# Will this change to a Trainium2 kernel pass its check?

The kernel runs 3 model parts in a row (ditxl, bertb, codegen350) on the 8 cores of one Trainium2 chip. It is written with Tile and Bass and kept as a source tree under src/, which a build step joins into one file. The check builds it, runs it in the instruction-level simulator with the race detector on, and compares the outputs with a reference. The source before the change passes.

## The change

~~~diff
--- a/src/bertb/config.py
+++ b/src/bertb/config.py
@@ -9,5 +9,5 @@
 B_V, B_O, G_A, B_A, B_DOWN, G_M, B_M, B_Q, B_K = 0, 6, 12, 18, 24, 30, 36, 42, 44
 C_GA, C_BA, C_UP, C_DOWN, ROWS = 46, 54, 62, 66, 74
 BROWS, WQKV, WO = 18, 20, 23
-WUP, WDN = (26, 27, 28, 29), (30, 32, 33, 34)
+WUP, WDN = (25, 26, 27, 28), (30, 32, 33, 34)
 
--- a/src/codegen350/config.py
+++ b/src/codegen350/config.py
@@ -5,5 +5,5 @@
 EPS = 1e-5
 PIECE = 24
 GROUP = 8
-KEYS = (31, 35, 24, 25)
+KEYS = (31, 35, 24, 29)
 
--- a/src/common/attn.py
+++ b/src/common/attn.py
@@ -96,7 +96,7 @@
     dve.reciprocal(a.rec[:], o[:, :, a.e : a.e + 1]).then_inc(s.at_mix, 1)
     dve.wait_ge(s.at_mix, a.b["mix"] + 2 * h + 1)
     dve.tensor_mul(a.mix[:, :, a.e * h : a.e * h + a.e], o[:, :, : a.e], a.rec[:].to_broadcast([128, n, a.e])).then_inc(s.at_mix, 1)
-def second_half(k, a, extra={}):
+def second_half(k, a, first=None, second=None):
     n = a.n
     row(k, a, 0, 1)
     empty_row(k, a, 0, 1, k.act)
@@ -105,7 +105,6 @@
         maximum(k, a, 1, i)
         t_tile(k, a, 0, i)
         exp(k, a, 0, i)
-        extra.get(i, lambda: None)()
         if i:
             pv(k, a, 0, i - 1)
     row(k, a, 1, 0)
@@ -113,9 +112,13 @@
     pv(k, a, 0, n - 1)
     row(k, a, 1, 1)
     empty_row(k, a, 1, 1, k.dve)
+    if first:
+        first()
     for i in range(n):
         t_tile(k, a, 1, i)
         exp(k, a, 1, i)
+        if i == 1 and second:
+            second()
         if i:
             pv(k, a, 1, i - 1)
         else:
--- a/src/ditxl/heads.py
+++ b/src/ditxl/heads.py
@@ -8,7 +8,7 @@
 def run(k):
     a, s, pe = heads(k), k.s, k.pe
     tile = lambda i: (attn.s_tile(k, a, 0, i), attn.maximum(k, a, 0, i))
-    bank = a.o_banks[1]
+    b0, b1 = a.o_banks
     qkv.tokens(k)
     columns.columns(k, 4)
     qkv.turn(k, 0)
@@ -28,6 +28,5 @@
     attn.row(k, a, 0, 0)
     attn.empty_row(k, a, 0, 0, k.act)
     pe.wait_ge(s.qv_act, 2)
-    attn.second_half(k, a, {
-        0: lambda: mod.second_sums(k, bank), 1: lambda: (mod.second_rest(k, bank), columns.second_biases(k)), 3: lambda: mod.second_rows(k, bank)})
+    attn.second_half(k, a, lambda: (mod.second_sums(k, b1), mod.second_rest(k, b1)), lambda: (columns.second_biases(k), mod.second_rows(k, b0)))
 
--- a/src/ditxl/load.py
+++ b/src/ditxl/load.py
@@ -7,11 +7,13 @@
     act.dma_start(t.d_cond[1:2, :16], g("cond")[:, 128:144]).then_inc(k.s.rows_m, 16)
     act.dma_start(t.d_rows1[:], g("b_mod")[0 : 2 * c.D].rearrange("(n p) -> n p", p=128)).then_inc(k.s.rows_1, 16)
 def short_rows(k):
-    t, g = k.t, lambda n: k.ins["ditxl_" + n].rearrange("(k p) n -> p k n", p=128)
-    for engine, x, i, n, sem in ((k.act, 3, 0, "q", k.s.w_q), (k.pool, 5, 2, "v", k.s.w_v)):
-        load = c.X[x]
-        engine.wait_ge(k.ring[load % RING], 16 * (load // RING + 1))
-        engine.dma_start(t.d_wqkv[:, i], g("w_" + n)).then_inc(sem, 16)
+    t, g, x = k.t, lambda n: k.ins["ditxl_" + n].rearrange("(k p) n -> p k n", p=128), c.X[3]
+    k.act.wait_ge(k.ring[x % RING], 16 * (x // RING + 1))
+    k.act.dma_start(t.d_wqkv[:, 0], g("w_q")).then_inc(k.s.w_q, 16)
+def late_rows(k):
+    g = k.ins["ditxl_w_v"].rearrange("(k p) n -> p k n", p=128)
+    k.pool.wait_ge(k.s.x_m1, 16)
+    k.pool.dma_start(k.t.d_wqkv[:, 2], g).then_inc(k.s.w_v, 16)
 def rows(k):
     t, sp, g = k.t, k.sp, lambda n: k.ins["ditxl_" + n]
     sp.wait_ge(k.s.su_pool, 2)
@@ -31,6 +33,7 @@
     x, wm, one = g("x").rearrange("(p j) d -> p j d", j=c.NT), g("w_mod"), 128 * c.M1
     tile = lambda j: (t.d_x[:, j, :], x[:, j, :])
     issue(k, c.X[0], [tile(0), tile(1), (t.d_wm1[:], wm[0:128, :one]), (t.d_wm1b[:], wm[128:144, :one]), tile(2), tile(3), tile(4), tile(5)])
+    k.sp.wait_ge(k.s.x_m1, 16)
     issue(k, c.WK, [(t.d_wqkv[:, 1], g("w_k").rearrange("(k p) n -> p k n", p=128))])
 def second(k):
     t, g = k.t, lambda n: k.ins["ditxl_" + n]
--- a/src/ditxl/mod.py
+++ b/src/ditxl/mod.py
@@ -81,11 +81,11 @@
     rest(k, k.bank(bank), k.t.d_wm2b, c.M2, c.WM2 + 1, k.t.d_m2, 4)
 def second_rows(k, bank):
     t = k.t
+    k.pe.wait_ge(k.s.at_mix, 2)
     rows(k, k.bank(bank), c.M2, t.d_m2, t.d_m2r, 4, 7)
     exchange.gather(k, t.d_m2a[:], t.d_m2r[:], k.s.x_m2, "R b f -> S b R f")
 def second_total(k, bank):
     t, s, dve = k.t, k.s, k.dve
-    k.pe.wait_ge(s.at_mix, 2)
     total(k, bank, c.M2, t.d_m2a, s.x_m2, 7)
     b = t.d_cols
     dve.wait_ge(s.md_pe, 7)
--- a/src/ditxl/out.py
+++ b/src/ditxl/out.py
@@ -14,6 +14,5 @@
         act.copy(t.d_out[:, u, 128 * f0 : 128 * (f0 + n)], ps[:, : 128 * n]).then_inc(s.ro_act, 1)
     h = c.HALVES[u]
     k.pool.wait_ge(s.ro_act, 2 * u + 2)
-    k.pool.wait_ge(s.x_hand_c, exchange.RECV)
     exchange.to_rank0(k, lambda r: k.y0[384 * h + c.L * r : 384 * h + c.L * (r + 1), :], t.d_out[:, u, :], (s.x_y0_0, s.x_y0_1)[u], s.sent0, s.own0)
 
--- a/src/schedule.py
+++ b/src/schedule.py
@@ -18,6 +18,7 @@
     load.short_rows(k)
     columns.first_biases(k, 6)
     mod.first(k, 7)
+    load.late_rows(k)
 def start(k):
     k.act.preload_act_table_set("exp_and_others")
     setup.constants(k)
@@ -35,18 +36,15 @@
     bqkv.columns(k, 4)
     oproj.project(k, 0), oproj.ln2_start(k, 0), oproj.ln2_end(k, 0), oproj.send_h2(k, 0)
     oproj.project(k, 1)
-    keys.turns(k, 0, (1, 2, 3))
-    keys.turned(k, k.pe, 3)
     up.up(k, 0)
     oproj.ln2_start(k, 1)
     up.up(k, 1)
-    oproj.ln2_end(k, 1)
+    oproj.ln2_end(k, 1), oproj.send_h2(k, 1)
     k.act.preload_act_table(ACT.Gelu_apprx_tanh)
     up.up(k, 2)
     bqkv.fixed(k)
     down.residual(k, 0)
     down.down(k, 0, 0, 6)
-    oproj.send_h2(k, 1)
     down.down(k, 0, 6, 9)
     down.total(k, 0, 0), bqkv.hand_over(k, 0)
     down.total(k, 0, 1), bqkv.hand_over(k, 1)
@@ -58,6 +56,9 @@
     bheads.run(k, lambda: (down.total(k, 0, 2), boproj.residual(k)))
     boproj.send_mix(k, 8)
     up.late(k, 3, 1)
+    k.pe.wait_ge(k.s.at_mix, 8)
+    keys.turns(k, 0, (0, 4, 5))
+    keys.turned(k, k.pe, 3)
     boproj.project(k)
     up.late(k, 4, 2)
     boproj.ln_start(k)
@@ -76,10 +77,10 @@
     ff.ln_start(k)
     down.down(k, 1, 0, 2)
     ff.ln_end(k)
-    down.down(k, 1, 2, 3)
     cqkv.hand_over(k)
+    k.pool.wait_ge(k.s.x_hand_c, exchange.RECV)
     out.rows(k, 0)
-    down.down(k, 1, 3, 7)
+    down.down(k, 1, 2, 7)
     rot.rotation(k, 5)
     k.pe.wait_ge(k.s.bd_act, 5)
     k.pe.wait_ge(k.s.ro_act, 1)
--- a/src/stream_order.py
+++ b/src/stream_order.py
@@ -10,17 +10,17 @@
     b.rows(k)
     b.first(k)
     g.rows(k)
-    g.keys(k, 2), g.keys(k, 3)
+    g.keys(k, 2)
     wait(s.x_mix0, RECV)
     b.up(k, 0)
     wait(s.at_pv, 2)
     wait(s.x_h2_02, RECV)
-    b.up(k, 1), b.up(k, 2)
+    b.up(k, 1)
     wait(s.x_hand1, RECV)
     wait(s.op_pe, 10)
-    b.up(k, 3), b.down(k, 0), g.keys(k, 0), b.down(k, 1)
+    b.up(k, 2), b.up(k, 3), g.keys(k, 3), b.down(k, 0), g.keys(k, 0)
     wait(s.x_bmix, RECV)
-    b.down(k, 2)
+    b.down(k, 1), b.down(k, 2)
     wait(s.rd_pe, 3)
     b.down(k, 3)
     wait(s.bo_pe, 3)
~~~

## Review

The diff reorders calls in src/schedule.py and moves loads and modulation work to other places in the program. Which calls stand before and after each moved one in src/schedule.py, and which banks are passed to them?

~~~text
$ cat -n src/schedule.py | sed -n '1,80p'
1	from concourse import mybir
2	from src.bertb import ff, qkv as bqkv
3	from src.bertb import heads as bheads
4	from src.bertb import oproj as boproj
5	from src.bertb import out as bout
6	from src.codegen350 import ff as cff
7	from src.codegen350 import keys, rot, scores
8	from src.codegen350 import qkv as cqkv
9	from src import stream_order as stream
10	from src.codegen350.load import COUNTS
11	from src.plan import FIRST, LOADED, SECOND, SUM
12	from src.common import exchange, setup
13	from src.common.warm import warm
14	from src.ditxl import columns, down, heads, ln1, load, mod, oproj, out, own, qkv, up
15	BF, ACT = mybir.dt.bfloat16, mybir.ActivationFunctionType
16	def first_vectors(k):
17	    mod.silu(k)
18	    load.short_rows(k)
19	    columns.first_biases(k, 6)
20	    mod.first(k, 7)
21	def start(k):
22	    k.act.preload_act_table_set("exp_and_others")
23	    setup.constants(k)
24	    load.early(k)
25	    qkv.fixed(k)
26	    mod.cond(k, 7)
27	    k.act.preload_act_table_set("natural_log_exp_and_others")
28	    ln1.ln1(k, lambda: first_vectors(k), lambda: mod.first_total(k, 7))
29	    mod.apply_first(k)
30	def ditxl(k):
31	    heads.run(k)
32	    oproj.send_mix(k)
33	    mod.second_total(k, 4)
34	    own.own_rows(k, 4)
35	    bqkv.columns(k, 4)
36	    oproj.project(k, 0), oproj.ln2_start(k, 0), oproj.ln2_end(k, 0), oproj.send_h2(k, 0)
37	    oproj.project(k, 1)
38	    keys.turns(k, 0, (1, 2, 3))
39	    keys.turned(k, k.pe, 3)
40	    up.up(k, 0)
41	    oproj.ln2_start(k, 1)
42	    up.up(k, 1)
43	    oproj.ln2_end(k, 1)
44	    k.act.preload_act_table(ACT.Gelu_apprx_tanh)
45	    up.up(k, 2)
46	    bqkv.fixed(k)
47	    down.residual(k, 0)
48	    down.down(k, 0, 0, 6)
49	    oproj.send_h2(k, 1)
50	    down.down(k, 0, 6, 9)
51	    down.total(k, 0, 0), bqkv.hand_over(k, 0)
52	    down.total(k, 0, 1), bqkv.hand_over(k, 1)
53	    for m in range(3):
54	        up.late(k, m, m + 1), up.gelu(k, 1, m, m + 1)
55	    k.act.preload_act_table_set("natural_log_exp_and_others")
56	def bertb(k):
57	    bqkv.products(k), bqkv.empty(k)
58	    bheads.run(k, lambda: (down.total(k, 0, 2), boproj.residual(k)))
59	    boproj.send_mix(k, 8)
60	    up.late(k, 3, 1)
61	    boproj.project(k)
62	    up.late(k, 4, 2)
63	    boproj.ln_start(k)
64	    k.pe.wait_ge(k.s.up_act, 8)
65	    keys.turns(k, 3, (3,))
66	    boproj.ln_end(k)
67	    k.act.preload_act_table(ACT.Gelu_apprx_tanh)
68	    up.gelu(k, 1, 3, 1), up.gelu(k, 1, 4, 2)
69	    keys.turned(k, k.pe, 4)
70	    ff.up(k), ff.residual(k)
71	    k.act.preload_act_table_set("natural_log_exp_and_others")
72	    keys.turns(k, 4, (6, 7))
73	    ff.down(k)
74	    rot.ranks(k), rot.masks(k)
75	    keys.turned(k, k.pe, 6)
76	    ff.ln_start(k)
77	    down.down(k, 1, 0, 2)
78	    ff.ln_end(k)
79	    down.down(k, 1, 2, 3)
80	    cqkv.hand_over(k)
~~~

The schedule shows keys.turns at line 38 using banks 1, 2, 3 before up.up, and mod.second_total at line 33 on bank 4 after heads.run. Hazards to settle: the second modulation (banks b1 and b0, at_mix and d_m2 order), W_V load on pool, tiles moved by WUP and KEYS, the ring order in src/stream_order.py, and banks 0, 4, 5 of keys.turns. In src/ditxl/mod.py, how do rows, rest and sums use banks and semaphores?

~~~text
$ cat -n src/ditxl/mod.py | sed -n '1,80p'
1	from src.common import exchange
2	from src.common.kernel import ACT, ALU, BF
3	from src.common.setup import IDENT
4	from src.common.stream import RING
5	from src.ditxl import config as c
6	def cond(k, bank):
7	    t, s = k.t, k.s
8	    k.pe.wait_ge(s.su_pool, IDENT)
9	    k.pe.wait_ge(s.rows_m, 32)
10	    ps = k.bank(bank, dt=BF)[:, :2]
11	    k.pe.transpose(ps, t.d_cond[:], t.ident[:2, :2]).then_inc(s.md_pe, 1)
12	    k.dve.wait_ge(s.md_pe, 1)
13	    k.dve.tensor_copy(t.d_cc[:], ps).then_inc(s.md_dve, 1)
14	    k.act.wait_ge(s.md_dve, 1)
15	    k.act.activation(t.d_th[:], t.d_cc[:], ACT.Tanh, scale=0.5).then_inc(s.md_act, 1)
16	    k.dve.wait_ge(s.md_dve, 1)
17	    k.dve.tensor_scalar(t.d_half[:], t.d_cc[:], 0.5, None, ALU.mult).then_inc(s.md_dve, 1)
18	def silu(k):
19	    t, s = k.t, k.s
20	    k.dve.wait_ge(s.md_dve, 2)
21	    k.dve.wait_ge(s.md_act, 1)
22	    k.dve.scalar_tensor_tensor(t.d_silu[:], t.d_th[:], 1.0, t.d_half[:], ALU.add, ALU.mult).then_inc(s.md_dve, 1)
23	def sums(k, ps, w, blocks, load):
24	    t, s, pe = k.t, k.s, k.pe
25	    pe.wait_ge(k.ring[load % RING], 16 * (load // RING + 1))
26	    pe.wait_ge(s.md_dve, 3)
27	    for b in blocks:
28	        pe.matmul(ps[:, b : b + 1], w[:, 128 * b : 128 * b + 128], t.d_silu[:, 0:1], start=b == 0, stop=False, skip_group_check=True)
29	def rest(k, ps, w, n, load, mine, pe_at):
30	    t, s, pe, dve = k.t, k.s, k.pe, k.dve
31	    pe.wait_ge(k.ring[load % RING], 16 * (load // RING + 1))
32	    for b in range(n):
33	        last = pe.matmul(ps[:, b : b + 1], w[:, 128 * b : 128 * b + 128], t.d_silu[:16, 1:2], start=False, stop=True, skip_group_check=True)
34	    last.then_inc(s.md_pe, 1)
35	    dve.wait_ge(s.md_pe, pe_at + 1)
36	    dve.tensor_copy(mine[:], ps[:, :n]).then_inc(s.md_dve, 1)
37	def rows(k, ps, n, mine, out, pe_at, dve_at):
38	    t, s, pe, dve = k.t, k.s, k.pe, k.dve
39	    pe.wait_ge(s.md_dve, dve_at + 1)
40	    pe.wait_ge(s.su_pool, IDENT + 1)
41	    pe.matmul(ps[:n, :128], mine[:], t.ident_f[:], start=True, stop=True).then_inc(s.md_pe, 1)
42	    dve.wait_ge(s.md_pe, pe_at + 2)
43	    dve.tensor_copy(out[:], ps[:n, :128]).then_inc(s.md_dve, 1)
44	    k.pool.wait_ge(s.md_dve, dve_at + 2)
45	def total(k, bank, n, every, sem, dve_at):
46	    t, s, pe = k.t, k.s, k.pe
47	    pe.wait_ge(sem, exchange.RECV)
48	    pe.wait_ge(s.md_dve, dve_at + 2)
49	    for r in range(8):
50	        last = pe.matmul(k.bank(bank)[:, :n], every[:, r, :], t.ident_f[:n, :n], start=r == 0, stop=r == 7)
51	    last.then_inc(s.md_pe, 1)
52	def first(k, bank):
53	    t, ps = k.t, k.bank(bank)
54	    sums(k, ps, t.d_wm1, range(c.M1), c.WM1)
55	    rest(k, ps, t.d_wm1b, c.M1, c.WM1 + 1, t.d_m1, 1)
56	    rows(k, ps, c.M1, t.d_m1, t.d_m1r, 1, 3)
57	    exchange.gather(k, t.d_m1a[:], t.d_m1r[:], k.s.x_m1, "R b f -> S b R f")
58	def first_total(k, bank):
59	    t, s, dve = k.t, k.s, k.dve
60	    total(k, bank, c.M1, t.d_m1a, s.x_m1, 3)
61	    ps = k.bank(bank)
62	    dve.wait_ge(s.md_pe, 4)
63	    dve.wait_ge(s.b1_dve, 1)
64	    dve.tensor_add(t.d_sh1[:], ps[:, 0:9], t.d_b1[:, 0:9]).then_inc(s.md_dve, 1)
65	    dve.tensor_add(t.d_sc1[:], ps[:, 9:18], t.d_b1[:, 9:18]).then_inc(s.md_dve, 1)
66	def apply_first(k):
67	    t, s, dve, act = k.t, k.s, k.dve, k.act
68	    dve.wait_ge(s.md_dve, 7)
69	    dve.wait_ge(s.ln_ev, c.NT)
70	    act.wait_ge(s.md_dve, 7)
71	    act.wait_ge(s.ln_ev, c.NT)
72	    for j in range(c.KC):
73	        sc, sh = t.d_sc1[:, j : j + 1], t.d_sh1[:, j : j + 1]
74	        if j % 3 == 2:
75	            act.activation(t.d_hT[:, j, :], t.d_xT[:, j, :], ACT.Identity, bias=sh, scale=sc).then_inc(s.md_ha, 1)
76	        else:
77	            dve.tensor_scalar(t.d_hT[:, j, :], t.d_xT[:, j, :], sc, sh, ALU.mult, ALU.add).then_inc(s.md_h, 1)
78	def second_sums(k, bank):
79	    sums(k, k.bank(bank), k.t.d_wm2, range(c.M2), c.WM2)
80	def second_rest(k, bank):
~~~

The md_pe and md_dve counts run in order: rest's copy gives md_dve 8 for the second modulation, and PE waits for it inside rows. In src/common/attn.py, which banks do pv and empty_row use, and what do they wait for?

~~~text
$ cat -n src/common/attn.py | sed -n '8,87p'
8	    return k.bank(a.slots[r % 3], 2 if a.n > 4 else 1)
9	def spans(a):
10	    return [(x, min(512, 128 * a.n - x)) for x in range(0, 128 * a.n, 512)]
11	def s_tile(k, a, h, i):
12	    s, pe, n, b = k.s, k.pe, a.n, a.b
13	    if h == 0 and i >= 3:
14	        pe.wait_ge(s.at_max, b["max"] + i - 2)
15	    elif h == 1 and i == 0:
16	        pe.wait_ge(s.at_max, b["max"] + n - 1)
17	    elif h == 1 and i == 1:
18	        pe.wait_ge(s.at_row, b["row"] + 1 + (n > 4))
19	    elif h == 1:
20	        pe.wait_ge(s.at_exp, b["exp"] + i - 1)
21	    r = i if h == 0 else n + 1 + 2 * i
22	    ps = slot(k, a, r)
23	    for x, w in spans(a):
24	        last = pe.matmul(ps[:, x : x + w], a.qT[h][:, 128 * i : 128 * i + 128], a.kT[h][:, x : x + w], start=True, stop=True)
25	    last.then_inc(s.at_pe, 1)
26	def maximum(k, a, h, i):
27	    s, dve, n = k.s, k.dve, a.n
28	    r = i if h == 0 else n + 1 + 2 * i
29	    dve.wait_ge(s.at_pe, a.b["pe"] + seen(a, r))
30	    dve.reduce_max(a.nmax[:, h * n + i : h * n + i + 1], slot(k, a, r)[:, : 128 * n], axis=AX.X, negate=True).then_inc(s.at_max, 1)
31	def parts(a):
32	    return (0, 4, a.n) if a.n > 4 else (0, 0, a.n)
33	def row(k, a, h, p):
34	    s, pe, n, b = k.s, k.pe, a.n, a.b
35	    r = n if h == 0 else 3 * n + 1
36	    first, last = parts(a)[p : p + 2]
37	    if p == 0 and h == 0:
38	        pe.wait_ge(s.at_max, b["max"] + n - 2)
39	    elif p == 0:
40	        pe.wait_ge(s.at_exp, b["exp"] + n - 1)
41	    if first == last:
42	        return
43	    pe.wait_ge(s.at_max, b["max"] + n * h + last)
44	    ps = slot(k, a, r)
45	    for i in range(first, last):
46	        mm = pe.matmul(ps[a.aug : a.aug + 1, 128 * i : 128 * i + 128], a.nmax[:, h * n + i : h * n + i + 1], k.t.ident[:], start=True, stop=True)
47	    mm.then_inc(s.at_pe, 1)
48	def empty_row(k, a, h, p, engine):
49	    n = a.n
50	    r = n if h == 0 else 3 * n + 1
51	    first, last = (128 * x for x in parts(a)[p : p + 2])
52	    if first == last:
53	        return
54	    engine.wait_ge(k.s.at_pe, a.b["pe"] + seen(a, r) - 1 + (p == 1))
55	    out, ps = a.qT[h][a.aug : a.aug + 1, first:last], slot(k, a, r)[a.aug : a.aug + 1, first:last]
56	    done = engine.copy(out, ps) if engine is k.act else engine.tensor_copy(out, ps)
57	    done.then_inc(k.s.at_row, 1)
58	def seen(a, r):
59	    more = a.n > 4
60	    return r + 1 + more * ((r >= a.n) + (r >= 3 * a.n + 1))
61	def t_tile(k, a, h, i):
62	    s, pe, n, b = k.s, k.pe, a.n, a.b
63	    if i == 0:
64	        pe.wait_ge(s.at_row, b["row"] + (h + 1) * (1 + (n > 4)))
65	    if h == 0:
66	        pe.wait_ge(s.at_max, b["max"] + n + i)
67	    elif i == 1:
68	        pe.wait_ge(s.at_exp, b["exp"] + n)
69	    elif i >= 3:
70	        pe.wait_ge(s.at_exp, b["exp"] + n + i - 2)
71	    r = n + 2 + 2 * i if h == 0 else 3 * n + 2 + i
72	    ps = slot(k, a, r)
73	    for x, w in spans(a):
74	        last = pe.matmul(ps[:, x : x + w], a.kT[h][:, 128 * i : 128 * i + 128], a.qT[h][:, x : x + w], start=True, stop=True)
75	    last.then_inc(s.at_pe, 1)
76	def exp(k, a, h, i):
77	    s, act, n = k.s, k.act, a.n
78	    r = n + 2 + 2 * i if h == 0 else 3 * n + 2 + i
79	    act.wait_ge(s.at_pe, a.b["pe"] + seen(a, r))
80	    act.activation(a.pT[:, h, i, :], slot(k, a, r)[:, : 128 * n], ACT.Exp, scale=a.scale).then_inc(s.at_exp, 1)
81	def pv(k, a, h, i):
82	    s, pe, n = k.s, k.pe, a.n
83	    pe.wait_ge(s.at_exp, a.b["exp"] + h * n + i + 1)
84	    w = a.e + 1
85	    o = k.bank(a.o_banks[h])
86	    for j in range(n):
87	        last = pe.matmul(o[:, w * j : w * j + w], a.pT[:, h, i, 128 * j : 128 * j + 128], a.vA[:, i, h, :w], start=i == 0 and j == 0, stop=i == n - 1, skip_group_check=True)
~~~

The lines show pv of half 1 overwriting bank b1 after at_exp, while rows (with its md_dve 8 wait) is called before pv(1, 0) in the new i equal to 1 position. The lines ended before mix, so its at_mix counts come from the hunk. Which bank numbers are b0 and b1, and what stands ahead on PE and DVE in src/ditxl/heads.py?

~~~text
$ cat -n src/ditxl/heads.py | sed -n '1,40p'
1	from src.common import attn
2	from src.ditxl import config as c
3	from src.ditxl import columns, mod, qkv
4	def heads(k):
5	    t = k.t
6	    zero = dict(pe=0, max=0, row=0, exp=0, pv=0, mix=0)
7	    return attn.Heads(c.NT, c.E, c.AUG, c.SCALE, (0, 2, 6), (4, 5), (t.d_qT0, t.d_qT1), (t.d_kT0, t.d_kT1), t.d_vA, t.d_pT, t.d_nmax, t.d_rec, t.d_mix, zero)
8	def run(k):
9	    a, s, pe = heads(k), k.s, k.pe
10	    tile = lambda i: (attn.s_tile(k, a, 0, i), attn.maximum(k, a, 0, i))
11	    bank = a.o_banks[1]
12	    qkv.tokens(k)
13	    columns.columns(k, 4)
14	    qkv.turn(k, 0)
15	    qkv.empty_turn(k, k.act, 0, 0), qkv.empty_turn(k, k.dve, 1, 0)
16	    qkv.turn(k, 1)
17	    qkv.empty_turn(k, k.act, 0, 1), qkv.empty_turn(k, k.act, 1, 1)
18	    pe.wait_ge(s.qt_dve, 1)
19	    tile(0)
20	    pe.wait_ge(s.qt_act, 2)
21	    tile(1)
22	    pe.wait_ge(s.qt_act, 3)
23	    tile(2)
24	    pe.wait_ge(s.co_dve, 1)
25	    qkv.v(k, 0)
26	    tile(3), tile(4), tile(5)
27	    qkv.v(k, 1)
28	    attn.row(k, a, 0, 0)
29	    attn.empty_row(k, a, 0, 0, k.act)
30	    pe.wait_ge(s.qv_act, 2)
31	    attn.second_half(k, a, {
32	        0: lambda: mod.second_sums(k, bank), 1: lambda: (mod.second_rest(k, bank), columns.second_biases(k)), 3: lambda: mod.second_rows(k, bank)})
~~~

The diff calls columns.second_biases from the second callback, between exp(1, 1) and pv(1, 0), and its body has not been seen. In src/ditxl/columns.py, which PSUM bank and semaphores does it use, and on which engines?

~~~text
$ cat -n src/ditxl/columns.py | sed -n '1,60p'
1	from src.common.kernel import ALU, BF
2	from src.ditxl import config as c
3	from src.ditxl.load import ROW_DMAS
4	def first_biases(k, bank):
5	    t, s = k.t, k.s
6	    k.pe.wait_ge(s.rows_1, 16)
7	    ps = k.bank(bank, dt=BF)[:, : c.M1]
8	    k.pe.transpose(ps, t.d_rows1[:], t.ident[: c.M1, : c.M1]).then_inc(s.b1_pe, 1)
9	    k.dve.wait_ge(s.b1_pe, 1)
10	    k.dve.tensor_scalar(t.d_b1[:, 9:18], ps[:, 9:18], 1.0, None, ALU.add)
11	    k.dve.tensor_copy(t.d_b1[:, 0:9], ps[:, 0:9]).then_inc(s.b1_dve, 1)
12	def columns(k, bank):
13	    t, s = k.t, k.s
14	    k.pe.wait_ge(s.rows_d, 16 * ROW_DMAS)
15	    ps = k.bank(bank, dt=BF)[:, : c.ROWS]
16	    k.pe.transpose(ps, t.d_rows[:], t.ident[: c.ROWS, : c.ROWS]).then_inc(s.co_pe, 1)
17	    k.dve.wait_ge(s.co_pe, 1)
18	    k.dve.tensor_copy(t.d_cols[:], ps).then_inc(s.co_dve, 1)
19	def second_biases(k):
20	    t, s = k.t, k.s
21	    k.dve.wait_ge(s.co_dve, 1)
22	    k.dve.tensor_copy(t.d_bm[:], t.d_cols[:, 0:36]).then_inc(s.co_dve, 1)
23	    k.dve.wait_ge(s.co_dve, 2)
24	    k.dve.tensor_scalar(t.d_bm[:, 18:27], t.d_cols[:, 18:27], 1.0, None, ALU.add).then_inc(s.co_dve, 1)
~~~

Banks b0 and b1 are 4 and 5, disjoint from slot pairs 0, 2 and 6, and second_biases uses DVE alone in src/ditxl/columns.py. In the diff, SP and Pool now wait for 16 on x_m1 although total in src/ditxl/mod.py waits for exchange.RECV. Who increments such a semaphore, on which queue, and what is RECV?

~~~text
$ cat -n src/common/exchange.py | sed -n '1,60p'
1	from concourse.replica_groups import CoreAddress, get_dma_mask_from_physical, logical_to_physical_core_id
2	RECV = 16
3	SENT = 16
4	TO0 = 4
5	def gather(k, every, mine, sem, pattern, sent=None):
6	    k.pool.remote_dma_broadcast_einops(every, mine, sem, sent or k.s.sent, repeat=pattern)
7	def scatter(k, every, mine, sem, pattern, sent=None):
8	    k.pool.remote_dma_broadcast_einops(every, mine, sem, sent or k.s.sent, rearrange=pattern)
9	def to_rank0(k, dst_of, src, sem, sent, own):
10	    for arm in k.pool.switch_core_id(n=128):
11	        rank = arm.logical % 8
12	        if rank == 0:
13	            k.pool.dma_start(dst_of(0), src).then_inc(own, 16)
14	            continue
15	        here = logical_to_physical_core_id(arm.logical)
16	        there = logical_to_physical_core_id(arm.logical - rank)
17	        mask, engines = get_dma_mask_from_physical(here, there), 0
18	        for bit in range(16):
19	            if mask >> bit & 1 and bin(engines).count("1") < TO0:
20	                engines |= 1 << bit
21	        peer = CoreAddress.from_physical(there)
22	        k.pool.remote_dma(dst_of(rank), src, sem, sent, peer.pnc, peer.rid, engines)
23	def wait_rank0(engine, sems, sends, sent, own):
24	    for arm in engine.switch_core_id(n=128):
25	        if arm.logical % 8:
26	            engine.wait_ge(sent, sends * TO0)
27	            continue
28	        engine.wait_ge(own, 16 * sends)
29	        for sem in sems:
30	            engine.wait_ge(sem, 7 * TO0)
~~~

The diff also shifts the ring order and entries WUP and KEYS; which lines of the whole source use WUP, WDN, KEYS, x_m1, x_hand_c or own0, or define turn or keys?

~~~text
$ grep -rnE '\bWUP\b|\bWDN\b|\bKEYS\b|x_hand_c|x_m1\b|def turn|own0|def keys' src
src/ditxl/down.py:11:            for i in (c.WDN, c.WDN + 1):
src/ditxl/config.py:14:X, WM1, WK, WO, WM2, XO, WUP, WDN = (0, 1, 4, 5, 6, 7), 2, 8, 9, 11, 13, 15, 16
src/ditxl/mod.py:57:    exchange.gather(k, t.d_m1a[:], t.d_m1r[:], k.s.x_m1, "R b f -> S b R f")
src/ditxl/mod.py:60:    total(k, bank, c.M1, t.d_m1a, s.x_m1, 3)
src/ditxl/up.py:9:        pe.wait_ge(k.ring[c.WUP % RING], 16 * (c.WUP // RING + 1))
src/ditxl/load.py:45:    issue(k, c.WUP, [(t.d_wup[:], kp(g("w_up"))), (t.d_wdn[:, :4, :], kp(wdn[0:512, :])), (t.d_wdn[:64, 4, :], wdn[512:576, :])])
src/ditxl/qkv.py:43:def turn(k, h):
src/ditxl/out.py:17:    k.pool.wait_ge(s.x_hand_c, exchange.RECV)
src/ditxl/out.py:18:    exchange.to_rank0(k, lambda r: k.y0[384 * h + c.L * r : 384 * h + c.L * (r + 1), :], t.d_out[:, u, :], (s.x_y0_0, s.x_y0_1)[u], s.sent0, s.own0)
src/ditxl/ln1.py:11:def turn(k, j):
src/schedule.py:136:        exchange.wait_rank0(k.sp, [s.x_y0_0, s.x_y0_1], 2, s.sent0, s.own0)
src/common/sems.py:3:    "w_q w_v b1_pe b1_dve rows_m rows_1 rows_d co_pe co_dve md_pe md_act md_dve md_h md_ha x_m1 x_m2 sd_st sd_ag sd_act ln_nm ln_ev ln_tp qk_pe qk_act qk_dve qv_pe qv_act qt_pe qt_act qt_dve own_pe own_dve "
src/common/sems.py:12:    "rows_c cr_pe cr_dve ck_pe ck_act ck_dve x_hand_c cl_pe cl_dve cl_act cq_pe cq_dve cq_act cs_pe cs_dve cs_act cf_pe cf_act cf_dve x_part x_out"
src/common/sems.py:14:NAMES = ["su_pool", "su_fix", "enda", "got0", "end", "got1", "end2", "late_q", "late_f", "late_v", "sent", "sent_h2", "sent_ff", "sent0", "own0", "sent1", "own1", "at_pe", "at_max", "at_row", "at_exp", "at_pv", "at_mix", *DITXL, *BERTB, *CODEGEN350, *STREAM]
src/stream_order.py:32:    wait(s.x_hand_c, RECV)
src/bertb/ff.py:21:                n = c.WUP[m // 6]
src/bertb/ff.py:40:            n = c.WDN[n]
src/bertb/config.py:12:WUP, WDN = (26, 27, 28, 29), (30, 32, 33, 34)
src/bertb/load.py:28:    issue(k, c.WUP[i], [cut(k, i)[0]])
src/bertb/load.py:30:    issue(k, c.WDN[i], [cut(k, i)[1]])
src/bertb/qkv.py:62:def turn_v(k):
src/codegen350/config.py:8:KEYS = (31, 35, 24, 25)
src/codegen350/load.py:10:def keys(k, i):
src/codegen350/load.py:11:    issue(k, c.KEYS[i], [piece(k, "k_past", i, (k.t.c_k0, k.t.c_k1, k.t.c_k2, k.t.c_k3)[i])])
src/codegen350/qkv.py:9:    exchange.gather(k, k.t.c_ya[:], k.t.b_y[:], k.s.x_hand_c, "R p k l -> S p R k l")
src/codegen350/qkv.py:16:    k.dve.wait_ge(s.x_hand_c, exchange.RECV)
src/codegen350/keys.py:12:def turn(k, r, bank):
src/codegen350/keys.py:17:        n = c.KEYS[first // c.PIECE]
src/codegen350/keys.py:29:def turns(k, first, banks):
src/codegen350/keys.py:32:def turned(k, engine, n):
~~~

RECV is 16 in src/common/exchange.py, so 16 on x_m1 is the full broadcast count. The new numbering of WUP and KEYS matches the new issue order from 24 to 31 as the hunks give it. For the moved keys.turns, which pieces, banks, tiles and waits do turn and turned in src/codegen350/keys.py use?

~~~text
$ cat -n src/codegen350/keys.py | sed -n '1,50p'
1	from src.common.kernel import BF
2	from src.common.stream import RING
3	from src.codegen350 import config as c
4	GROUPS = c.B // c.GROUP
5	def tile(k, b):
6	    t = k.t
7	    return (t.c_k0, t.c_k1, t.c_k2, t.c_k3)[b // c.PIECE], b % c.PIECE
8	def key_t(k, b):
9	    v, i = tile(k, b)
10	    return v[:, i, :]
11	ORDER = (6, 7, 8, 9, 10, 11, 0, 1, 2, 3, 4, 5)
12	def turn(k, r, bank):
13	    s, pe, engine = k.s, k.pe, (k.act, k.dve)[r % 2]
14	    first = c.GROUP * ORDER[r]
15	    v, i = tile(k, first)
16	    if i == 0:
17	        n = c.KEYS[first // c.PIECE]
18	        pe.wait_ge(k.ring[n % RING], 16 * (n // RING + 1))
19	    ps = k.bank(bank, dt=BF)
20	    for b in range(c.GROUP):
21	        last = pe.transpose(ps[:, 128 * b : 128 * b + 128], v[:, i + b, :], k.t.ident[:])
22	    last.then_inc(s.ck_pe, 1)
23	    engine.wait_ge(s.ck_pe, r + 1)
24	    out, src = v[:, i : i + c.GROUP, :], ps.rearrange("p (b n) -> p b n", n=128)
25	    if engine is k.act:
26	        engine.copy(out, src).then_inc(s.ck_act, 1)
27	    else:
28	        engine.tensor_copy(out, src).then_inc(s.ck_dve, 1)
29	def turns(k, first, banks):
30	    for i, bank in enumerate(banks):
31	        turn(k, first + i, bank)
32	def turned(k, engine, n):
33	    engine.wait_ge(k.s.ck_act, (n + 1) // 2)
34	    engine.wait_ge(k.s.ck_dve, n // 2)
~~~

The moved keys.turns now runs on banks 0, 4 and 5 after bheads.run, boproj.send_mix(k, 8) and up.late, and the PE waits at_mix 8. Which banks and waits do the BERT heads use in src/bertb/heads.py?

~~~text
$ cat -n src/bertb/heads.py | sed -n '1,60p'
1	from src.common import attn
2	from src.bertb import config as c
3	from src.bertb import qkv
4	from src.ditxl.config import NT as N
5	BASE = dict(pe=4 * N + 4, max=2 * N, row=4, exp=2 * N, pv=2, mix=4)
6	O_BANKS = (6, 7)
7	def run(k, between):
8	    t, s, pe = k.t, k.s, k.pe
9	    a = attn.Heads(c.NT, c.E, c.AUG, c.SCALE, qkv.BANKS, O_BANKS, (t.b_qT0, t.b_qT1), (t.b_kT0, t.b_kT1), t.b_vA, t.b_pT, t.b_nmax, t.b_rec, t.b_mix, BASE)
10	    pe.wait_ge(s.bq_act, 2)
11	    pe.wait_ge(s.bq_dve, 2)
12	    for i in range(c.NT):
13	        if i == 2:
14	            qkv.turn_v(k)
15	            pe.wait_ge(s.bq_act, 4)
16	        attn.s_tile(k, a, 0, i), attn.maximum(k, a, 0, i)
17	    between()
18	    attn.row(k, a, 0, 0)
19	    attn.second_half(k, a)
~~~

What other readers and writers use PSUM banks around the moved turns: which lines of the source name k.bank?

~~~text
$ grep -rnE 'k\.bank\(|def late|def gelu|def residual|def total' src
src/ditxl/down.py:19:        ps = k.bank(BANKS[u][m % 3])[:, :384]
src/ditxl/down.py:32:def residual(k, u):
src/ditxl/down.py:35:def total(k, u, p):
src/ditxl/down.py:37:    ps = k.bank(SUM_BANKS[u][p])[:, : 3 * c.L]
src/ditxl/columns.py:7:    ps = k.bank(bank, dt=BF)[:, : c.M1]
src/ditxl/columns.py:15:    ps = k.bank(bank, dt=BF)[:, : c.ROWS]
src/ditxl/mod.py:10:    ps = k.bank(bank, dt=BF)[:, :2]
src/ditxl/mod.py:45:def total(k, bank, n, every, sem, dve_at):
src/ditxl/mod.py:50:        last = pe.matmul(k.bank(bank)[:, :n], every[:, r, :], t.ident_f[:n, :n], start=r == 0, stop=r == 7)
src/ditxl/mod.py:53:    t, ps = k.t, k.bank(bank)
src/ditxl/mod.py:61:    ps = k.bank(bank)
src/ditxl/mod.py:79:    sums(k, k.bank(bank), k.t.d_wm2, range(c.M2), c.WM2)
src/ditxl/mod.py:81:    rest(k, k.bank(bank), k.t.d_wm2b, c.M2, c.WM2 + 1, k.t.d_m2, 4)
src/ditxl/mod.py:84:    rows(k, k.bank(bank), c.M2, t.d_m2, t.d_m2r, 4, 7)
src/ditxl/mod.py:93:    dve.tensor_add(t.d_mod[:].rearrange("p m f -> p (m f)"), k.bank(bank)[:, : c.M2], t.d_bm[:]).then_inc(s.md_dve, 1)
src/ditxl/own.py:9:    ps = k.bank(bank, dt=BF)[:, : c.KC * 2 * c.L].rearrange("p (f h l) -> p f h l", h=2, l=c.L)
src/ditxl/up.py:13:            last = pe.matmul(k.bank(BANKS[m])[:n, :384], t.d_wup[:, j, 128 * m : 128 * m + n], t.d_h2a0[:, :, j, :], start=j == 0, stop=j == c.KC - 1)
src/ditxl/up.py:19:def gelu(k, u, m, bank):
src/ditxl/up.py:22:    act.activation(t.d_hid[:n, m, :], k.bank(bank)[:n, :384], ACT.Gelu_apprx_tanh, bias=t.d_cols[:n, c.B_UP + m : c.B_UP + m + 1]).then_inc(s.up_act, 1)
src/ditxl/up.py:23:def late(k, m, bank):
src/ditxl/up.py:30:        last = pe.matmul(k.bank(bank)[:n, :384], t.d_wup[:, j, 128 * m : 128 * m + n], t.d_h2a1[:, :, j, :], start=j == 0, stop=j == c.KC - 1)
src/ditxl/qkv.py:23:            last = pe.matmul(k.bank(TILE_BANK[n])[:, :288], t.d_hT[:, j, 128 * n : 128 * n + 128], t.d_wqkv[:, 0:2, j, :], start=j == 0, stop=j == c.KC - 1)
src/ditxl/qkv.py:29:        src = k.bank(TILE_BANK[n])[:, :288]
src/ditxl/qkv.py:35:    ps = k.bank(V_BANK[u])
src/ditxl/qkv.py:50:        ps = k.bank(TURN_BANK[h][i], 2)
src/ditxl/qkv.py:59:    ps, bias = k.bank(TURN_BANK[h][i], 2)[: c.E, : c.T], t.d_cols[: c.E, at : at + 1]
src/ditxl/out.py:9:        ps = k.bank(b, dt=BF)[: c.L, :]
src/ditxl/ln1.py:16:    slot, xh = k.bank(3 * (j % 2), 3), t.d_xh[:, j % 3, :]
src/ditxl/ln1.py:22:    slot = k.bank(3 * (j % 2), 3)[:, : 128 * c.KC].rearrange("p (f n) -> p f n", n=128)
src/ditxl/oproj.py:18:    ps = k.bank(TURN[u], dt=BF)[:, : c.KC * c.L].rearrange("p (f l) -> p f l", l=c.L)
src/ditxl/oproj.py:32:        out = k.bank(GROUP[u][g])
src/common/warm.py:4:        k.pe.matmul(k.bank(bank), k.t.ident[:], rhs, start=True, stop=True)
src/common/norm_t.py:15:    ps = k.bank(m.banks[0])[:, : m.tokens]
src/common/norm_t.py:23:    ps = k.bank(m.banks[0])[:, : m.tokens].unsqueeze(1).to_broadcast(shape)
src/common/norm_t.py:30:    ps = k.bank(m.banks[1])[:, : m.tokens]
src/common/attn.py:8:    return k.bank(a.slots[r % 3], 2 if a.n > 4 else 1)
src/common/attn.py:85:    o = k.bank(a.o_banks[h])
src/common/attn.py:92:    o = k.bank(a.o_banks[h])[:, : n * w].rearrange("p (j w) -> p j w", w=w)
src/bertb/ff.py:10:    at = lambda q, i: k.bank(UP[q])[:, c.L * i : c.L * i + c.L]
src/bertb/ff.py:30:        act.activation(t.b_hid[:, PER * q : PER * q + PER, :], k.bank(UP[q])[:, : PER * c.L].rearrange("p (m l) -> p m l", l=c.L), ACT.Gelu_apprx_tanh).then_inc(s.bu_act, 1)
(74 lines in all)
~~~

keys.py shows turns 0 to 2 reading piece 2, load 24, and turn 3 reading piece 3, now load 29. The wait for load 24 on PE now comes only after at_mix 8. A ring semaphore is shared by loads 24 and 24 plus RING. RING comes from src/common/stream.py by import: what is its value, and what does issue wait for before it reuses a semaphore?

~~~text
$ cat -n src/common/stream.py | sed -n '1,50p'
1	RING = 8
2	NAMES = [f"stream{i}" for i in range(RING)]
3	def issue(k, first, loads):
4	    for i, (dst, src) in enumerate(loads, first):
5	        if i >= RING:
6	            k.sp.wait_ge(k.ring[i % RING], 16 * (i // RING))
7	        k.sp.dma_start(dst, src).then_inc(k.ring[i % RING], 16)
8	def issue_by_rank(k, first, count, loads_of):
9	    for i in range(first, first + count):
10	        if i >= RING:
11	            k.sp.wait_ge(k.ring[i % RING], 16 * (i // RING))
12	    for arm in k.sp.switch_core_id(n=128):
13	        for i, (dst, src) in enumerate(loads_of(arm.logical % 8), first):
14	            k.sp.dma_start(dst, src).then_inc(k.ring[i % RING], 16)
~~~

RING is 8 and issue waits for the previous load on the same semaphore, so ring counts are closed. Open: the removed keys.turned stood on PE before up.up, and send_h2(k, 1) now writes peers sooner. Which bank constants, op waits and d_h2a1 placements does the source show?

~~~text
$ grep -rnE '^[A-Z_0-9, ]*(BANK|GROUP|TURN)[A-Z_0-9, ]* = |d_h2a1|c_k3|(pe|pool)\.wait_ge\((k\.)?s\.(op_|up_|x_h2|l2_|ln2)|\bMOD_|banks=' src
src/ditxl/down.py:5:BANKS = ((0, 4, 5), (1, 2, 3))
src/ditxl/down.py:6:SUM_BANKS = ((6, 7, 6), (1, 2, 3))
src/ditxl/down.py:13:            pe.wait_ge(s.op_act, 12)
src/ditxl/down.py:22:                pe.wait_ge(s.up_act, 5 * u + j + 1)
src/ditxl/down.py:41:        pe.wait_ge(s.up_act, 5)
src/ditxl/plan.py:51:        ("d_h2a0", every, BF, "oproj", "upn"), ("d_pr0", every, BF, "oproj", "upn"), ("d_h2a1", every, BF, "oproj", "boproj"),
src/ditxl/up.py:5:BANKS = (1, 2, 3, 6, 7)
src/ditxl/up.py:30:        last = pe.matmul(k.bank(bank)[:n, :384], t.d_wup[:, j, 128 * m : 128 * m + n], t.d_h2a1[:, :, j, :], start=j == 0, stop=j == c.KC - 1)
src/ditxl/qkv.py:4:TILE_BANK = (6, 7, 0, 1, 2, 3)
src/ditxl/qkv.py:5:V_BANK = (4, 5)
src/ditxl/qkv.py:6:TURN_BANK = ((6, 0), (2, 6))
src/ditxl/out.py:4:BANKS = ((0, 4), (1, 2))
src/ditxl/oproj.py:7:TURN = (0, 4)
src/ditxl/oproj.py:8:GROUP = ((1, 2, 3), (5, 0, 4))
src/ditxl/oproj.py:27:    pe.wait_ge(s.op_dve, DVE * u + 1)
src/ditxl/oproj.py:56:        k.pool.wait_ge(s.op_dve, DVE * u + 6 + 3 * p + 3)
src/ditxl/oproj.py:60:        exchange.gather(k, (t.d_h2a0, t.d_h2a1)[u][:, :, f, :], t.d_h2[:, u, f, :], getattr(s, f"x_h2_{u}{p}"), "R p k l -> S p R k l", sent=s.sent_h2)
src/schedule.py:64:    k.pe.wait_ge(k.s.up_act, 8)
src/common/arena.py:4:BANK = 512
src/common/arena.py:5:BANKS = 8
src/bertb/ff.py:13:            pe.wait_ge(s.up_act, 9)
src/bertb/qkv.py:6:BANKS = (0, 4, 5)
src/bertb/heads.py:6:O_BANKS = (6, 7)
src/bertb/out.py:4:BANK = 2
src/bertb/oproj.py:6:TURN, GROUP, STATS = 0, (4, 5), (6, 7)
src/codegen350/config.py:7:GROUP = 8
src/codegen350/scores.py:4:S, TURN, SELF, ROW, SP, DEN, OUT = 0, 4, 5, 6, 7, 1, 2
src/codegen350/load.py:11:    issue(k, c.KEYS[i], [piece(k, "k_past", i, (k.t.c_k0, k.t.c_k1, k.t.c_k2, k.t.c_k3)[i])])
src/codegen350/qkv.py:5:BANKS = {"q": 0, "k": 4, "v": 5, "qr": 1, "kr": 2}
src/codegen350/keys.py:4:GROUPS = c.B // c.GROUP
src/codegen350/keys.py:7:    return (t.c_k0, t.c_k1, t.c_k2, t.c_k3)[b // c.PIECE], b % c.PIECE
~~~

The lines show up on banks 1, 2, 3, 6, 7, BERT attention on 0, 4, 5, BERT output projection on 0 and (4, 5), and both d_h2a0 and d_h2a1 placed from oproj on, the first to upn and the second to boproj. PE's waits in up.up and the first loads of src/stream_order.py stay open. What does the check say of the changed kernel?

## Verdict

1. The second modulation moves into half 1 of attention: sums and rest on bank 5, rows on bank 4. Before, all used bank 5. PE reaches pv(1, 0) after rows has waited md_dve 8, the copy out of bank 5 (mod.py 36, 39).
2. The weightiest risk is rows overwriting bank 4 while DVE's mix of half 0 still reads it. The at_mix wait of 2 moves ahead of rows; reciprocal and tensor_mul each add 1, from base 0 (heads.py 6), so 2 means both reads are over. second_total on bank 4 waits md_dve 9, the rows copy.
3. SP and Pool wait x_m1 16, which is RECV, after the loads that feed it are issued, and Pool also after the gather. No cycle shows.
4. The new stream order gives loads 24 to 31 as up 25 to 28 and KEYS 24, 29, 31 state; issue waits for the previous load on each of 8 semaphores.
5. keys.turns reads piece 2 through banks 0, 4, 5, the BERT attention slots. at_mix 8 (base 4 plus 4) ends that attention; turned(3) precedes boproj.project on 0, 4, 5.
6. send_h2(k, 1) comes sooner; plan.py 51 starts d_h2a1 at oproj like d_h2a0, which is sent earlier still. That makes it likely safe.
7. Open: PE waits inside up.up after the removed turned, and when the memory of d_wm2 is reused. Both are weighed as likely held.

Forecast: passes.

## The check

~~~text
tile_stack_ditxl_bertb_codegen350.py: 43 modules, 1812 lines
Relative error of output 0 in the simulator: 2.491e-03
Relative error of output 1 in the simulator: 5.698e-03
Relative error of output 2 in the simulator: 7.306e-03
1 passed
~~~

## What the pass rests on

The check answered that the changed kernel passes. The weightiest guard is the PE wait for at_mix 2 in second_rows, before the matmul into bank 4 that DVE's mix of half 0 reads. Does the check fail with that wait gone, and by what message?

DVE's reciprocal and tensor_mul of half 0 read the attention output in bank 4, and rows then overwrites it. Inside rows PE waits for md_dve 8 and for su_pool. md_dve 8 is reached by the rest copy that DVE issues in the first callback, ahead of the mix, so it orders nothing after the mix. Without the wait the PE matmul into bank 4 and the DVE reads of bank 4 should be unordered, and the race detector should report them.

~~~diff
--- a/src/ditxl/mod.py
+++ b/src/ditxl/mod.py
@@ -81,7 +81,6 @@
     rest(k, k.bank(bank), k.t.d_wm2b, c.M2, c.WM2 + 1, k.t.d_m2, 4)
 def second_rows(k, bank):
     t = k.t
-    k.pe.wait_ge(k.s.at_mix, 2)
     rows(k, k.bank(bank), c.M2, t.d_m2, t.d_m2r, 4, 7)
     exchange.gather(k, t.d_m2a[:], t.d_m2r[:], k.s.x_m2, "R b f -> S b R f")
 def second_total(k, bank):
~~~

Likely a PSUM bank conflict, on bank 4, between the PE matmul of rows and the DVE reciprocal of half 0.

~~~text
tile_stack_ditxl_bertb_codegen350.py: 43 modules, 1811 lines
E   concourse.bass_interp.WorkerRaceCondition: Worker process crashed during simulation: 1 (exit code 1), 2 (exit code 1), 3 (exit code 1), 4 (exit code 1), 5 (exit code 1), 6 (exit code 1), 7 (exit code 1), 8 (exit code 1)
E   Worker 1 raised bass_rust.PsumBankConflict: PSUM bank conflict (core 0): PE WRITE(banks) and the earlier DVE READ(banks) both use PSUM bank 4, partitions 0-31, and nothing orders them: the earlier instruction is DVE instruction #66 and engine PE is only synchronized with DVE instructions through #65. Two engines may not access one 2048-byte PSUM bank within the same 32-partition quadrant at the same time, reads included and whether or not their bytes overlap (here partitions 0-127 on DVE and 0-35 on PE): the bank is one single-ported RAM per partition and the hardware does not arbitrate. On trn2 the NEFF runs to completion and NRT reports TRAINIUM_NC_ERROR_TYPE_PSUM_COLLISION (NRT_EXEC_COMPLETED_WITH_ERR, code 1004), a colliding read can return corrupted data and a colliding Activation or DVE write is mostly dropped; measured for every pairing of a PE write, an Activation read or write and a DVE read or write in one block, clean across quadrants and across banks. Order the two with a semaphore wait, or put them on different banks. (neuron-cc's scheduler fences such pairs, in a pa
E   Prior Instruction I-2230 : DVE Reciprocal wait:S[at_pv]>=1 out=[dt.float32@timed_kernel/d_rec_122_set:[[6, 128], [1, 6]]] in=[dt.float32@banks_set+2120:[[4096, 128], [73, 6]]]  update:S[at_mix]++1 layer=timed_kernel
E   Current Instruction I-2244 :  PE Matmult wait:S[su_pool]>=5 out=[dt.float32@banks_set+2048:[[4096, 36], [1, 128]]] in=[dt.float32@timed_kernel/ident_f_96_set:[[128, 128], [1, 128]], dt.float32@timed_kernel/d_m2_113_set:[[36, 128], [1, 36]]] start_tensor_calc=True stop_tensor_calc=True tile_size=(128, 64) tile_position=(0, 0)  update:S[md_pe]++1 layer=timed_kernel
E   Prior READ AP: PhysicalAccessPattern(ap=[[4096, 128], [73, 6]], offset=2120, dtype=dt.float32, dynamic_ap_info=None, memref='banks', memsetref='banks_set', shape_register=None, bass_ap=None)
E   Current WRITE AP: PhysicalAccessPattern(ap=[[4096, 36], [1, 128]], offset=2048, dtype=dt.float32, dynamic_ap_info=None, memref='banks', memsetref='banks_set', shape_register=None, bass_ap=None)
E   Prior Instruction Traceback:
E     File "test_sim_stack_ditxl_bertb_codegen350.py", line 1161, in test_tile_stack_ditxl_bertb_codegen350
E       _rtest()
E     File "test_sim_stack_ditxl_bertb_codegen350.py", line 867, in test_tile_stack_ditxl_bertb_codegen350
E       _ret = tile_stack_ditxl_bertb_codegen350_kernel(tc, ins, outs)
E     File "src/main.py:27, in tile_stack_ditxl_bertb_codegen350_kernel
E       schedule__program(k)
E     File "src/schedule.py:131, in schedule__program
E       schedule__ditxl(k)
E     File "src/schedule.py:32, in schedule__ditxl
E       ditxl_heads__run(k)
E     File "src/ditxl/heads.py:31, in ditxl_heads__run
E       common_attn__second_half(k, a, lambda: (ditxl_mod__second_sums(k, b1), ditxl_mod__second_rest(k, b1)), lambda: (ditxl_columns__second_biases(k), ditxl_mod__second_rows(k, b0)))
E     File "src/common/attn.py:125, in common_attn__second_half
E       common_attn__finish(k, a, 0)
E     File "src/common/attn.py:96, in common_attn__finish
E       dve.reciprocal(a.rec[:], o[:, :, a.e : a.e + 1]).then_inc(s.at_mix, 1)
E   Current Instruction Traceback:
E     File "test_sim_stack_ditxl_bertb_codegen350.py", line 1161, in test_tile_stack_ditxl_bertb_codegen350
E       _rtest()
E     File "test_sim_stack_ditxl_bertb_codegen350.py", line 867, in test_tile_stack_ditxl_bertb_codegen350
E       _ret = tile_stack_ditxl_bertb_codegen350_kernel(tc, ins, outs)
E     File "src/main.py:27, in tile_stack_ditxl_bertb_codegen350_kernel
E       schedule__program(k)
E     File "src/schedule.py:131, in schedule__program
E       schedule__ditxl(k)
E     File "src/schedule.py:32, in schedule__ditxl
E       ditxl_heads__run(k)
E     File "src/ditxl/heads.py:31, in ditxl_heads__run
E       common_attn__second_half(k, a, lambda: (ditxl_mod__second_sums(k, b1), ditxl_mod__second_rest(k, b1)), lambda: (ditxl_columns__second_biases(k), ditxl_mod__second_rows(k, b0)))
E     File "src/common/attn.py:121, in common_attn__second_half
E       second()
E     File "src/ditxl/heads.py:31, in <lambda>
E       common_attn__second_half(k, a, lambda: (ditxl_mod__second_sums(k, b1), ditxl_mod__second_rest(k, b1)), lambda: (ditxl_columns__second_biases(k), ditxl_mod__second_rows(k, b0)))
...
E       ditxl_mod__rows(k, k.bank(bank), ditxl_config__M2, t.d_m2, t.d_m2r, 4, 7)
E     File "src/ditxl/mod.py:41, in ditxl_mod__rows
E       pe.matmul(ps[:n, :128], mine[:], t.ident_f[:], start=True, stop=True).then_inc(s.md_pe, 1)
E   (The other workers' errors are in this exception's `raised`, and on stderr.)
1 failed
~~~

## Why

In the changed kernel, second_rows in src/ditxl/mod.py has PE wait for at_mix 2 before its matmul writes bank 4. DVE's reciprocal and tensor_mul of half 0 (src/common/attn.py) read that bank, and each adds 1 to at_mix. The check passed with this wait; with it alone removed, worker 1 raised PsumBankConflict inside a WorkerRaceCondition: nothing ordered PE's write of bank 4 after DVE's Reciprocal. The runs do not isolate the change's other moves.

To carry away: in the source before the change and in the version that passed, PE's wait for at_mix 2 stands ahead of its first modulation write to bank 4 after half 0's attention output there, and the version without that wait failed.

Read before the verdict: src/schedule.py:1-80, src/ditxl/mod.py:1-80, src/common/attn.py:8-87, src/ditxl/heads.py:1-40, src/ditxl/columns.py:1-60, src/common/exchange.py:1-60, src/codegen350/keys.py:1-50, src/bertb/heads.py:1-60, src/common/stream.py:1-50.
